# Will this change to a Trainium2 kernel pass its check?

The kernel runs 3 model parts in a row (unet, mamba780, pythia1b) on the 8 cores of one Trainium2 chip. It is written with Tile and Bass and kept as a source tree under src/, which a build step joins into one file. The check builds it, runs it in the instruction-level simulator with the race detector on, and compares the outputs with a reference. The source before the change passes.

## The change

~~~diff
--- a/src/mamba/config.py
+++ b/src/mamba/config.py
@@ -11,5 +11,5 @@
 }
 GA, TV, TP, PARAM_ROWS = 0, 12, 24, 32
 ORDER = (2, 0, 1)
-PG, Z, DT, U, WO, END = 32, 38, 44, 50, 56, 57
+PG, Z, DT, U, WO, END = 32, 38, 44, 51, 57, 58
 
--- a/src/mamba/weights.py
+++ b/src/mamba/weights.py
@@ -1,6 +1,6 @@
 from concourse import bass
 from src.common import stream
-from src.mamba.config import GA, PG, TP, TV
+from src.mamba.config import GA, PG, TP, TV, U
 def by_tiles(dst, src):
     head = src[0:1280].rearrange("(r x) c -> r x c", x=160)
     yield dst[:, 0:8], head[:, 0:128].rearrange("r x c -> x r c")
@@ -9,16 +9,19 @@
     yield dst[:, 10], src[1280:1408]
     yield dst[0:96, 11], src[1440:1536]
     yield dst[96:128, 11], src[1408:1440]
-def run(kit):
+def inputs(kit):
     m, ins, core = kit.m, kit.ins, kit.core["sync"]
-    u, at = ins["mamba780_w_u"], PG
+    at = PG
     for dst, src in (
-        (m["mpg"], u[:, 3072:3328]),
+        (m["mpg"], ins["mamba780_w_u"][:, 3072:3328]),
         (m["mz"][:, :, 0:384], ins["mamba780_w_z"]),
         (m["mz"][:, :, 384:390], ins["mamba780_w_dt"][:, bass.ds(core * 6, 6)]),
-        (m["mu"], u[:, bass.ds(core * 384, 384)]),
     ):
         at = stream.issue(kit, at, by_tiles(dst, src))
+    return at
+def rest(kit):
+    m, ins, core = kit.m, kit.ins, kit.core["sync"]
+    at = stream.issue(kit, U, by_tiles(m["mu"], ins["mamba780_w_u"][:, bass.ds(core * 384, 384)]))
     wo = ins["mamba780_w_o"].rearrange("(r p k) c -> p r (k c)", p=128, k=3)
     return stream.issue(kit, at, [(m["mwo"].rearrange("p (r k) c -> p r (k c)", k=3), wo)])
 PARAM_LOADS = 6 + 2 + 4
--- a/src/pythia/config.py
+++ b/src/pythia/config.py
@@ -17,5 +17,5 @@
 }
 PARAMS = (("g_a", 16), ("b_a", 16), ("g_m", 16), ("b_m", 16), ("b_o", 16), ("b_down", 16), ("b_up", 8))
 GA, BA, GM, BM, BO, BD, BU = 0, 16, 32, 48, 64, 80, 96
-K, V, QKV, UP, OUT, DOWN, END = 57, 58, 59, 62, 66, 67, 71
+K, V, QKV, UP, OUT, DOWN, END = 50, 58, 59, 62, 66, 67, 71
 
--- a/src/schedule.py
+++ b/src/schedule.py
@@ -19,9 +19,10 @@
     weights.projections(kit, "kq")
     stream.hold(kit, recv[2], 112)
     weights.projections(kit, "v")
-    at = mamba_weights.run(kit)
+    at = mamba_weights.inputs(kit)
+    pythia_weights.cache(kit, "pK", at)
     stream.hold(kit, recv[4], 16)
-    pythia_weights.cache(kit, "pK", at)
+    mamba_weights.rest(kit)
     stream.hold(kit, recv[5], 48)
     pythia_weights.cache(kit, "pV", V)
     pythia_weights.first(kit)
--- a/src/unet/conv.py
+++ b/src/unet/conv.py
@@ -9,18 +9,22 @@
 def bias(kit, out, row, cols, width, **flags):
     ones = kit.m["ones"][0 : row.shape[0], 0:1].to_broadcast([row.shape[0], width])
     return kit.nc.tensor.matmul(out, row[:, cols], ones, **flags)
-def part(kit, w, row, ps, lo, hi, tiles, residual, silu=None):
+def part(kit, w, row, ps, lo, hi, tiles, residual, silu=None, load=None):
     nc, m, s = kit.nc, kit.m, kit.s
     if tiles[0] == 0:
-        if silu is not None:
+        if load is not None:
             nc.tensor.wait_ge(s.act, silu + 1)
         bias(kit, ps, row, slice(0, 128), hi - lo, start=True, stop=False)
-    for t in tiles:
-        if silu is not None:
-            nc.tensor.wait_ge(s.act, silu + share.chunk(t))
-        for j, slot in enumerate(taps(t)):
-            stop = t == 9 and j == 2 and not residual
-            mm = nc.tensor.matmul(ps, w[:, slot, 0:128], m["hp"][:, t, 1 + lo + j : 1 + hi + j], start=False, stop=stop)
+    order = [(t, j) for t in tiles for j in range(3)] if load is None else [(t, j) for j in range(3) for t in tiles]
+    for t, j in order:
+        if load is not None:
+            if j == 0:
+                nc.tensor.wait_ge(s.act, silu + share.chunk(t))
+            if t in (0, 8):
+                at = load + 2 * j + t // 8
+                nc.tensor.wait_ge(s.ring[at % 8], 16 * (at // 8 + 1))
+        stop = (t, j) == (9, 2) and not residual
+        mm = nc.tensor.matmul(ps, w[:, taps(t)[j], 0:128], m["hp"][:, t, 1 + lo + j : 1 + hi + j], start=False, stop=stop)
     if residual and tiles[-1] == 9:
         for b in range(lo // 128, (hi + 127) // 128):
             a, z = max(lo, 128 * b), min(hi, 128 * b + 128)
@@ -50,9 +54,7 @@
     banks = [kit.ps[i] for i in BANKS[rnd - 1]]
     p0, p1, rem = banks[0][:, 0:cut], banks[2][:, 0 : 512 - cut], banks[3][0:32]
     pe.wait_ge(s.par[1], 112)
-    for i in range(6):
-        pe.wait_ge(s.ring[(load + i) % 8], 16 * ((load + i) // 8 + 1))
-    part(kit, w, row, p0, 0, cut, range(10), residual, n.act - 8).then_inc(s.pe)
+    part(kit, w, row, p0, 0, cut, range(10), residual, n.act - 8, load).then_inc(s.pe)
     rest(kit, w, banks[1], n.act - 4)
     part(kit, w, row, p1, cut, 512, range(4), residual)
     pe.wait_ge(s.dve, n.dve + 3)
--- a/src/unet/weights.py
+++ b/src/unet/weights.py
@@ -24,10 +24,10 @@
         loads.append((dst[:, 24 + 2 * j : 26 + 2 * j], rows[:, 128:160].rearrange("r (k t) c -> r k (t c)", t=2)))
     loads = [(d.rearrange("p t c -> p (t c)"), s) for d, s in loads]
     if at == C1:
-        at = stream.issue(kit, at, loads[:2])
+        at = stream.issue(kit, at, loads[:4])
         biases(kit)
         stream.hold(kit, kit.s.recv[0], 32)
-        loads = loads[2:]
+        loads = loads[4:]
     return stream.issue(kit, at, loads)
 def convs(kit):
     begin(kit)
~~~

## Review

The diff reorders the matmuls of part in src/unet/conv.py. This look starts from that hunk: what do taps, part and its callers do, which slots does each (t, j) read, and which waits stand before them?

~~~text
$ cat -n src/unet/conv.py | sed -n '1,80p'
1	from src.common import exchange, groupnorm, groups
2	from src.common import pe as pe_warm
3	from src.unet import share
4	from src.unet.config import B2, B3, C1, C2, EPS, G2, G3
5	BANKS = ((5, 6, 7, 0, 1), (2, 3, 4, 5, 6))
6	IDLE = (2, 7)
7	def taps(t):
8	    return [8 * j + t if t < 8 else 16 + 2 * j + t for j in range(3)]
9	def bias(kit, out, row, cols, width, **flags):
10	    ones = kit.m["ones"][0 : row.shape[0], 0:1].to_broadcast([row.shape[0], width])
11	    return kit.nc.tensor.matmul(out, row[:, cols], ones, **flags)
12	def part(kit, w, row, ps, lo, hi, tiles, residual, silu=None):
13	    nc, m, s = kit.nc, kit.m, kit.s
14	    if tiles[0] == 0:
15	        if silu is not None:
16	            nc.tensor.wait_ge(s.act, silu + 1)
17	        bias(kit, ps, row, slice(0, 128), hi - lo, start=True, stop=False)
18	    for t in tiles:
19	        if silu is not None:
20	            nc.tensor.wait_ge(s.act, silu + share.chunk(t))
21	        for j, slot in enumerate(taps(t)):
22	            stop = t == 9 and j == 2 and not residual
23	            mm = nc.tensor.matmul(ps, w[:, slot, 0:128], m["hp"][:, t, 1 + lo + j : 1 + hi + j], start=False, stop=stop)
24	    if residual and tiles[-1] == 9:
25	        for b in range(lo // 128, (hi + 127) // 128):
26	            a, z = max(lo, 128 * b), min(hi, 128 * b + 128)
27	            mm = nc.tensor.matmul(ps[:, a - lo : z - lo], m["xo"][:, b, 0:128], m["identb"][:, a % 128 : a % 128 + z - a], start=False, stop=z == hi)
28	    return mm
29	def rest(kit, w, ps, silu):
30	    nc, m, s = kit.nc, kit.m, kit.s
31	    i = 0
32	    for t in range(10):
33	        nc.tensor.wait_ge(s.act, silu + share.chunk(t))
34	        for j, slot in enumerate(taps(t)):
35	            g = groups.group(i)
36	            mm = nc.tensor.matmul(ps[g], w[:, slot, 128:160], m["hp"][:, t, 1 + j : 513 + j], start=i < 4, stop=i >= 26)
37	            i += 1
38	    mm.then_inc(s.pe)
39	def total(kit, row, out, residual):
40	    nc, m, s = kit.nc, kit.m, kit.s
41	    nc.tensor.matmul(out, m["sel4"], m["rp"], start=True, stop=False)
42	    for b in range(4 if residual else 0):
43	        nc.tensor.matmul(out[:, 128 * b : 128 * b + 128], m["xo"][:, b, 128:160], m["identb"], start=False, stop=False)
44	    bias(kit, out, row, slice(128, 160), 512, start=False, stop=True).then_inc(s.pe)
45	def run(kit, n, rnd, name, load, residual):
46	    nc, m, s = kit.nc, kit.m, kit.s
47	    v, pe, a, g = nc.vector, nc.tensor, nc.scalar, nc.gpsimd
48	    w, row = m[name], m[name.replace("c", "crow")]
49	    (_, cut), _ = share.parts(rnd)
50	    banks = [kit.ps[i] for i in BANKS[rnd - 1]]
51	    p0, p1, rem = banks[0][:, 0:cut], banks[2][:, 0 : 512 - cut], banks[3][0:32]
52	    pe.wait_ge(s.par[1], 112)
53	    for i in range(6):
54	        pe.wait_ge(s.ring[(load + i) % 8], 16 * ((load + i) // 8 + 1))
55	    part(kit, w, row, p0, 0, cut, range(10), residual, n.act - 8).then_inc(s.pe)
56	    rest(kit, w, banks[1], n.act - 4)
57	    part(kit, w, row, p1, cut, 512, range(4), residual)
58	    pe.wait_ge(s.dve, n.dve + 3)
59	    total(kit, row, rem, residual)
60	    part(kit, w, row, p1, cut, 512, range(4, 10), residual).then_inc(s.pe)
61	    pe_warm.warm(kit, IDLE[rnd - 1], 4)
62	    v.wait_ge(s.sent, n.sent)
63	    v.wait_ge(s.pe, n.pe + 1)
64	    v.tensor_copy(m["hs"][:, 0:cut], p0).then_inc(s.dve)
65	    v.bn_stats(m["bn"][:, 0, 0:6], p0).then_inc(s.dve)
66	    v.wait_ge(s.pe, n.pe + 2)
67	    v.tensor_copy(m["rp"], banks[1]).then_inc(s.dve)
68	    v.wait_ge(s.pe, n.pe + 3)
69	    v.tensor_copy(m["hr"], rem).then_inc(s.dve)
70	    v.bn_stats(m["bn"][0:32, 1, 0:6], rem).then_inc(s.dve)
71	    at = groupnorm.moments(kit, n._replace(dve=n.dve + 5), 1, 1).dve
72	    g.wait_ge(s.credit[0], 16 * rnd)
73	    g.wait_ge(s.dve, n.dve + 1)
74	    share.main(kit, rnd, 0)
75	    g.wait_ge(s.dve, n.dve + 4)
76	    share.rem(kit, rnd, 0)
77	    share.rem(kit, rnd, 1)
78	    a.wait_ge(s.sent, n.sent)
79	    a.wait_ge(s.pe, n.pe + 4)
80	    a.copy(m["hs"][:, cut:512], p1).then_inc(s.act)
~~~

taps in src/unet/conv.py lines 7-8 gives slots 8j to 8j+7 for tiles 0-7 and 24+2j, 25+2j for tiles 8-9; the changed waits use load+2j+t//8. From the diff's src/unet/weights.py hunk: in which order are the six loads issued, and what stands around the hold that moves from after two loads to after four?

~~~text
$ cat -n src/unet/weights.py | sed -n '1,60p'
1	from concourse import bass
2	from src.common import stream
3	from src.unet.config import C1, C2, HEAD_PARAMS, PARAMS, ROWS, WK, WQ, WV, X
4	def row(kit, name):
5	    vec = kit.ins["unet_" + name]
6	    return vec if len(vec.shape) == 2 else vec.unsqueeze(0)
7	def begin(kit):
8	    m = kit.m
9	    stream.issue(kit, X, [(m["xo"], kit.ins["unet_x"].rearrange("(b p) c -> p b c", p=128))])
10	    for i, name in enumerate(PARAMS):
11	        kit.nc.scalar.dma_start(out=m["urow"][i : i + 1], in_=row(kit, name)).then_inc(kit.s.par[0], 16)
12	def biases(kit):
13	    q, m = kit.nc.sync, kit.m
14	    for name, dst, i in ROWS:
15	        q.dma_start(out=m[dst][i : i + 1], in_=row(kit, name)).then_inc(kit.s.par[1], 16)
16	    for i, name in enumerate(HEAD_PARAMS):
17	        vec = kit.ins["unet_" + name].rearrange("(t k) -> t k", k=128)
18	        q.dma_start(out=m["hrow"][10 * i : 10 * i + 10], in_=vec).then_inc(kit.s.par[1], 16)
19	def conv(kit, name, at):
20	    dst, loads = kit.m[name], []
21	    for j in range(3):
22	        rows = kit.ins["unet_w_" + name][j].rearrange("(r x) c -> r x c", x=160)
23	        loads.append((dst[:, 8 * j : 8 * j + 8], rows[:, 0:128].rearrange("r (k t) c -> r k (t c)", t=8)))
24	        loads.append((dst[:, 24 + 2 * j : 26 + 2 * j], rows[:, 128:160].rearrange("r (k t) c -> r k (t c)", t=2)))
25	    loads = [(d.rearrange("p t c -> p (t c)"), s) for d, s in loads]
26	    if at == C1:
27	        at = stream.issue(kit, at, loads[:2])
28	        biases(kit)
29	        stream.hold(kit, kit.s.recv[0], 32)
30	        loads = loads[2:]
31	    return stream.issue(kit, at, loads)
32	def convs(kit):
33	    begin(kit)
34	    conv(kit, "c1", C1)
35	    for lane in range(3):
36	        stream.hold(kit, kit.s.recv[lane], 32)
37	    conv(kit, "c2", C2)
38	def heads(kit, name, at):
39	    core, loads = kit.core["sync"], []
40	    for lo, col in ((0, core * 128), (128, core // 4 * 128 + 1024)):
41	        dst = kit.m["w" + name][:, :, lo : lo + 128]
42	        rows = kit.ins["unet_w_" + name][:, bass.ds(col, 128)].rearrange("(r x) c -> r x c", x=160)
43	        loads.append((dst[:, 0:8], rows[:, 0:128].rearrange("r x c -> x r c")))
44	        loads += [(dst[:, 8 + a], rows[:, 128 + 16 * a : 144 + 16 * a]) for a in range(2)]
45	    return stream.issue(kit, at, loads)
46	def projections(kit, names):
47	    if "sync" not in kit.core:
48	        kit.core["sync"] = kit.nc.sync.partition_id()
49	    for name in names:
50	        at = heads(kit, name, {"k": WK, "q": WQ, "v": WV}[name])
51	    if "v" in names:
52	        src = kit.ins["unet_w_o"].rearrange("(t p) c -> p t c", p=128)
53	        stream.issue(kit, at, [(kit.m["wo"], src)])
~~~

The six loads are issued j by j, main slots then the two remainder slots, so load+2j+t//8 names the DMA of slot taps(t)[j] (src/unet/weights.py lines 21-24, src/unet/conv.py line 8). From stream.issue and stream.hold in those lines and the diff: who else issues, holds or waits on ring, and who reads the constants K, U, PG, WO, V?

~~~text
$ grep -rnE '\.ring\b|stream\.|def (issue|hold)|\b(END|PG|WO|C1|C2|WK|WQ|WV) ?(=|,)|\bring\b|\bWO\b|\bpythia_config|config\.(K|V|U|Z)\b' src
src/main.py:4:from src.pythia import config as pythia_config
src/main.py:7:    return {**unet_config.SHARDS, **mamba_config.SHARDS, **pythia_config.SHARDS}
src/mamba/proj.py:4:from src.mamba.config import DT, PG, U, Z
src/mamba/proj.py:10:        kit.nc.tensor.wait_ge(kit.s.ring[load % 8], 16 * (load // 8 + 1))
src/mamba/config.py:14:PG, Z, DT, U, WO, END = 32, 38, 44, 50, 56, 57
src/mamba/weights.py:3:from src.mamba.config import GA, PG, TP, TV
src/mamba/weights.py:21:        at = stream.issue(kit, at, by_tiles(dst, src))
src/mamba/weights.py:23:    return stream.issue(kit, at, [(m["mwo"].rearrange("p (r k) c -> p r (k c)", k=3), wo)])
src/mamba/out.py:4:from src.mamba.config import COLS, EPS, WO
src/mamba/out.py:20:    pe.wait_ge(s.ring[WO % 8], 16 * (WO // 8 + 1))
src/pythia/config.py:20:K, V, QKV, UP, OUT, DOWN, END = 57, 58, 59, 62, 66, 67, 71
src/pythia/attn.py:11:        pe.wait_ge(s.ring[load % 8], 16 * (load // 8 + 1))
src/pythia/attn.py:101:    nc.tensor.wait_ge(s.ring[V % 8], 16 * (V // 8 + 1))
src/pythia/weights.py:5:    return stream.issue(kit, at, [(kit.m[name], src.rearrange("b one r e -> r (b one) e"))])
src/pythia/weights.py:8:    loads = [(m["pqkv"][:, :, 256 * i : 256 * i + 256], stream.rows(ins["pythia1b_w_" + n])) for i, n in enumerate("qkv")]
src/pythia/weights.py:9:    at = stream.issue(kit, QKV, loads)
src/pythia/weights.py:10:    src = stream.rows(ins["pythia1b_w_up"])
src/pythia/weights.py:11:    return stream.issue(kit, at, [(m["pup"][:, 4 * i : 4 * i + 4], src[:, 4 * i : 4 * i + 4]) for i in range(4)])
src/pythia/weights.py:14:    down = stream.rows(ins["pythia1b_w_down"])
src/pythia/weights.py:15:    src = {"pwo": stream.rows(ins["pythia1b_w_o"]), "pdA": down[:, 0:2], "pdB": down[:, 2:3], "pdC": down[:, 3:5], "pdD": down[:, 5:8]}
src/pythia/weights.py:16:    return stream.issue(kit, at, [(m[name], src[name])])
src/pythia/ffn.py:9:        pe.wait_ge(s.ring[load % 8], 16 * (load // 8 + 1))
src/pythia/ffn.py:42:        pe.wait_ge(s.ring[load % 8], 16 * (load // 8 + 1))
src/pythia/ffn.py:50:    pe.wait_ge(s.ring[OUT % 8], 16 * (OUT // 8 + 1))
src/pythia/cache.py:5:    nc.tensor.wait_ge(s.ring[K % 8], 16 * (K // 8 + 1))
src/schedule.py:10:from src.pythia.config import END, OUT, V
src/schedule.py:18:    stream.hold(kit, recv[2], 64)
src/schedule.py:20:    stream.hold(kit, recv[2], 112)
src/schedule.py:23:    stream.hold(kit, recv[4], 16)
src/schedule.py:25:    stream.hold(kit, recv[5], 48)
src/schedule.py:47:        g.wait_ge(s.ring[i], 16 * ((END - 1 - i) // 8 + 1))
src/schedule.py:58:        stream.hold(kit, s.pe, turned)
src/schedule.py:62:            stream.hold(kit, s.pe, n.pe - proj.PE_END + group)
src/schedule.py:68:        stream.hold(kit, s.pe, qkv.pe)
src/common/kit.py:19:        self.ring = [tc.alloc_semaphore(f"ring{i}") for i in range(RING)]
src/common/stream.py:2:def hold(kit, sem, value):
src/common/stream.py:4:def issue(kit, first, loads, engine=None):
src/common/stream.py:5:    q, ring = engine or kit.nc.sync, kit.s.ring
src/common/stream.py:9:            q.wait_ge(ring[i % RING], 16 * (i // RING))
src/common/stream.py:10:        q.dma_start(out=dst, in_=src).then_inc(ring[i % RING], 16)
(59 lines in all)
~~~

From the diff's src/schedule.py hunk: what stands before and after the holds on recv[4] and recv[5], and which pythia and mamba calls follow?

~~~text
$ cat -n src/schedule.py | sed -n '1,70p'
1	from src.common import consts, pe, stream
2	from src.common.kit import N
3	from src.mamba import block, handover, out, prenorm, proj
4	from src.mamba import plan as mamba_plan
5	from src.mamba import weights as mamba_weights
6	from src.pythia import block as pythia_block
7	from src.pythia import cache, norm
8	from src.pythia import plan as pythia_plan
9	from src.pythia import weights as pythia_weights
10	from src.pythia.config import END, OUT, V
11	from src.unet import attn, conv, intake, output, weights
12	from src.unet import plan as unet_plan
13	GRANTS = 8
14	ROWS = [*consts.ROWS, *unet_plan.ROWS, *mamba_plan.ROWS, *pythia_plan.ROWS]
15	def early_loads(kit):
16	    recv = kit.s.recv
17	    weights.convs(kit)
18	    stream.hold(kit, recv[2], 64)
19	    weights.projections(kit, "kq")
20	    stream.hold(kit, recv[2], 112)
21	    weights.projections(kit, "v")
22	    at = mamba_weights.run(kit)
23	    stream.hold(kit, recv[4], 16)
24	    pythia_weights.cache(kit, "pK", at)
25	    stream.hold(kit, recv[5], 48)
26	    pythia_weights.cache(kit, "pV", V)
27	    pythia_weights.first(kit)
28	def unet(kit, n):
29	    n = consts.build(kit, n)
30	    early_loads(kit)
31	    n = intake.run(kit, n)
32	    n = conv.first(kit, n, mamba_weights.params)
33	    n = conv.second(kit, n, pythia_weights.parameters)
34	    n = attn.run(kit, n)
35	    pe.warm(kit, 2, 16)
36	    n = output.run(kit, n)
37	    return cache.turn(kit, n, range(6), (2, 6))
38	def settle(kit, n):
39	    g, s = kit.nc.gpsimd, kit.s
40	    for lane, count in ((5, 64), (6, 64), (7, 16)):
41	        g.wait_ge(s.recv[lane], count)
42	        g.sem_inc(s.rows, 1)
43	    g.wait_ge(s.recv[0], 128)
44	    g.wait_ge(s.sent, n.sent)
45	    g.wait_ge(s.gone, 16 * GRANTS)
46	    for i in range(8):
47	        g.wait_ge(s.ring[i], 16 * ((END - 1 - i) // 8 + 1))
48	    g.sem_inc(s.settled, 1)
49	def run(kit):
50	    s, m, done = kit.s, kit.m, {}
51	    with kit.tc.tile_critical(name="all", done=done):
52	        n = unet(kit, N())
53	        turned = n.pe
54	        n = norm.setup(kit, n, 4)
55	        n = prenorm.setup(kit, n)
56	        pe.warm(kit, 1, 12)
57	        n = block.project(kit, n)
58	        stream.hold(kit, s.pe, turned)
59	        at = pythia_weights.rest(kit, "pwo", OUT)
60	        at = pythia_weights.rest(kit, "pdB", at)
61	        for name, group in (("pdA", 8), ("pdC", 17)):
62	            stream.hold(kit, s.pe, n.pe - proj.PE_END + group)
63	            at = pythia_weights.rest(kit, name, at)
64	        n = block.scan(kit, n)
65	        values = n.pool - 5
66	        rows = n
67	        n, qkv = pythia_block.project(kit, n)
68	        stream.hold(kit, s.pe, qkv.pe)
69	        pythia_weights.rest(kit, "pdD", at)
70	        n = pythia_block.attend(kit, n, qkv, values)
~~~

The diff moves pK ahead of the recv[4] hold, which stands before it in src/schedule.py lines 23-24, and the indices 50, 51-56, 57, 58 stay consecutive after the change. Followed from the diff's tile names c1, pK, mu, mwo, hp, mz: where are these placed in memory, who lies on the same bytes, and which other lines name them?

~~~text
$ grep -rnE '"(c1|c2|pK|pV|mu|mwo|mz|mpg|hp)"|\[.?"?(alias|over|place)|def (place|plan|alloc|tile)|alloc_|tile\(|recv\[4\]|recv\[0\]' src
src/main.py:8:def tile_stack_unet_mamba780_pythia1b_kernel(tc, ins, outs):
src/mamba/proj.py:11:def tile(kit, bank, w, lo, xg_at=None):
src/mamba/proj.py:21:        mm = nc.tensor.matmul(kit.ps[Z_BANK[b]][:, 0:390], m["xg"][:, t, 128 * b : 128 * b + 128], m["mz"][:, t, 0:390], start=t == 0, stop=t == 11)
src/mamba/proj.py:39:    tile(kit, 0, m["mpg"], 0, xg_at)
src/mamba/proj.py:41:    tile(kit, 1, m["mpg"], 128)
src/mamba/proj.py:53:    tile(kit, 0, m["mu"], 0)
src/mamba/proj.py:60:    tile(kit, 1, m["mu"], 128)
src/mamba/proj.py:71:    tile(kit, 0, m["mu"], 256)
src/mamba/plan.py:7:    ("mz", 51200, (128, 12, 392), BF16, U_IN, M_PROJ),
src/mamba/plan.py:8:    ("mu", 60608, (128, 12, 384), BF16, U_IN, M_PROJ),
src/mamba/plan.py:9:    ("mpg", V, (128, 12, 256), BF16, U_IN, M_PROJ),
src/mamba/plan.py:10:    ("mwo", 76928, (128, 24, 192), BF16, U_IN, M_OUT),
src/mamba/weights.py:16:        (m["mpg"], u[:, 3072:3328]),
src/mamba/weights.py:17:        (m["mz"][:, :, 0:384], ins["mamba780_w_z"]),
src/mamba/weights.py:18:        (m["mz"][:, :, 384:390], ins["mamba780_w_dt"][:, bass.ds(core * 6, 6)]),
src/mamba/weights.py:19:        (m["mu"], u[:, bass.ds(core * 384, 384)]),
src/mamba/weights.py:23:    return stream.issue(kit, at, [(m["mwo"].rearrange("p (r k) c -> p r (k c)", k=3), wo)])
src/mamba/out.py:25:        mm = pe.matmul(ps, lhs, m["mwo"][:, k], start=k == 0, stop=k == 23)
src/pythia/final.py:18:    pe.wait_ge(s.recv[0], 128)
src/pythia/attn.py:106:            mm = nc.tensor.matmul(mix[:, at : at + 1], m["pV"][:, b, 128 * e : 128 * e + 128], m["pTb"][:, FIRST + b : FIRST + b + 1], start=True, stop=True)
src/pythia/plan.py:5:    ("pK", 86144, (128, 24, 256), BF16, U_IN, U_O),
src/pythia/plan.py:6:    ("pV", 98432, (128, 24, 256), BF16, U_IN, P_AT),
src/pythia/weights.py:4:    src = kit.ins["pythia1b_" + {"pK": "k_past", "pV": "v_past"}[name]]
src/pythia/cache.py:14:            mm = nc.tensor.transpose(ps[:, 128 * k : 128 * k + 128], m["pK"][:, b, 128 * e : 128 * e + 128], m["identb"])
src/schedule.py:23:    stream.hold(kit, recv[4], 16)
src/schedule.py:24:    pythia_weights.cache(kit, "pK", at)
src/schedule.py:26:    pythia_weights.cache(kit, "pV", V)
src/schedule.py:43:    g.wait_ge(s.recv[0], 128)
src/common/kit.py:17:        self.pe, self.act, self.dve, self.pool = (tc.alloc_semaphore(f"{n}_at") for n in ("pe", "act", "dve", "pool"))
src/common/kit.py:18:        self.par = [tc.alloc_semaphore(f"par{i}") for i in range(5)]
src/common/kit.py:19:        self.ring = [tc.alloc_semaphore(f"ring{i}") for i in range(RING)]
src/common/kit.py:20:        self.sent, self.gone, self.rows, self.settled = (tc.alloc_semaphore(n) for n in ("sent", "gone", "rows", "settled"))
src/common/kit.py:21:        self.recv = [tc.alloc_semaphore(f"recv{i}", fresh=True) for i in range(LANES)]
src/common/kit.py:22:        self.credit = [tc.alloc_semaphore(f"credit{i}", fresh=True) for i in range(4)]
src/common/arena.py:18:def place(nc, rows):
src/common/arena.py:20:    nc.alloc_sbuf_tensor("arena", [128, TOTAL], mybir.dt.uint8)
src/common/arena.py:21:    return {n: nc.alloc_sbuf_tensor_at(n, list(s), d, offset=BASE + o)[:] for n, o, s, d, _, _ in rows}
src/common/arena.py:23:    return [nc.alloc_psum_tensor(f"bank{i}", [128, 512], F32)[:] for i in range(8)]
src/unet/intake.py:10:    for ap in (m["mv"], m["hp"][:, :, 1:2], m["hp"][:, :, 514:515]):
src/unet/output.py:24:    pe.wait_ge(s.recv[4], 16)
(57 lines in all)
~~~

Lines now printed place pK at 86144-98432 (24*256*2 = 12288 bytes) with phase U_IN, mwo at 76928-86144, mu at 60608-69824, mz at 51200-60608 and mpg at V. src/schedule.py line 14 joins unet_plan's rows with those of consts, mamba and pythia: which U-Net tiles lie at 86144-98432, and in which phases, and where does c1 lie?

~~~text
$ cat -n src/unet/plan.py | sed -n '1,70p'
1	from src.common.arena import BF16, F32, U_AT, U_C1, U_C2, U_IN, U_O, U_QKV
2	D = 168064
3	E = D + 24576
4	ROWS = [
5	    ("c1", 0, (128, 30, 160), BF16, U_IN, U_C1),
6	    ("c2", 9600, (128, 30, 160), BF16, U_IN, U_C2),
7	    ("G", 19200, (128, 10, 512), BF16, U_IN, U_C2),
8	    ("wq", 30720, (128, 10, 256), BF16, U_IN, U_QKV),
9	    ("wk", 35840, (128, 10, 256), BF16, U_IN, U_QKV),
10	    ("wv", 40960, (128, 10, 256), BF16, U_IN, U_QKV),
11	    ("wo", 46080, (128, 10, 160), BF16, U_IN, U_O),
12	    ("xo", 49280, (128, 4, 160), BF16, U_IN, U_C2),
13	    ("hp", D, (128, 10, 516), BF16, U_IN, U_QKV),
14	    ("Gm", D + 10336, (128, 8, 640), BF16, U_QKV, U_O),
15	    ("hs", 29440, (128, 640), BF16, U_IN, U_O),
16	    ("hr", D + 21824, (32, 512), BF16, U_IN, U_O),
17	    ("hx", D + 22848, (128, 10, 128), BF16, U_QKV, U_QKV),
18	    ("x2", E + 864, (128, 512), F32, U_C2, U_O),
19	    ("x2r", E + 2912, (32, 512), F32, U_C2, U_O),
20	    ("rp", E + 4960, (128, 512), F32, U_C1, U_O),
21	    ("urow", E + 7008, (6, 160), BF16, U_IN, U_IN),
22	    ("crow1", E + 7328, (2, 160), BF16, U_IN, U_C1),
23	    ("crow2", E + 7648, (1, 160), BF16, U_IN, U_C2),
24	    ("urow_o", E + 7968, (1, 160), BF16, U_IN, U_O),
25	    ("hrow", E + 8288, (30, 128), BF16, U_IN, U_IN),
26	    ("pc", E + 8544, (128, 6, 2), F32, U_IN, U_C2),
27	    ("ph", E + 8608, (128, 30), F32, U_IN, U_IN),
28	    ("po", E + 8736, (128, 3, 2), F32, U_IN, U_AT),
29	    ("bn", E + 8768, (128, 2, 12), F32, U_IN, U_C2),
30	    ("mv", E + 8864, (128, 2, 3), F32, U_IN, U_C2),
31	    ("gs", E + 8896, (4, 4), F32, U_IN, U_C2),
32	    ("aff", E + 8928, (128, 3, 2, 2), F32, U_IN, U_C2),
33	    ("AF", E + 8992, (128, 3, 10, 2), F32, U_IN, U_QKV),
34	    ("q", 0, (128, 640), BF16, U_QKV, U_AT),
35	    ("km", 1280, (128, 2, 512), BF16, U_QKV, U_AT),
36	    ("va", 3328, (128, 4, 256), BF16, U_QKV, U_AT),
37	    ("p", 15360, (128, 10, 512), BF16, U_AT, U_AT),
38	    ("pT", 9472, (128, 4, 512), BF16, U_AT, U_AT),
39	    ("mixn", 13568, (128, 5, 128), BF16, U_AT, U_O),
40	    ("smax", 14848, (128, 40), F32, U_AT, U_AT),
41	]
~~~

src/unet/plan.py answers that no U-Net tile lies at 86144-98432: offsets end near 50560 or start at D = 168064, and c1 lies at 0-9600. The mamba, pythia and constants rows remain open. From src/mamba/plan.py lines 7-10 and src/pythia/plan.py lines 5-6: which other rows live in a U phase lie on pK, mu or mwo, and what is V?

~~~text
$ grep -rnE '^ +\("[A-Za-z0-9_]+", ([0-9]{5}|[A-CF-Z]).*, U_|^[A-Z](, [A-Z])* = |^[A-Z_0-9, ]+= range|^BASE|^TOTAL|^RING|^C1, |^[A-Z0-9, ]+C1|^ROWS' src
src/mamba/plan.py:2:D = 168064
src/mamba/plan.py:3:S = 5120
src/mamba/plan.py:4:V = 69824
src/mamba/plan.py:5:C = 209312
src/mamba/plan.py:6:ROWS = [
src/mamba/plan.py:7:    ("mz", 51200, (128, 12, 392), BF16, U_IN, M_PROJ),
src/mamba/plan.py:8:    ("mu", 60608, (128, 12, 384), BF16, U_IN, M_PROJ),
src/mamba/plan.py:9:    ("mpg", V, (128, 12, 256), BF16, U_IN, M_PROJ),
src/mamba/plan.py:10:    ("mwo", 76928, (128, 24, 192), BF16, U_IN, M_OUT),
src/mamba/plan.py:11:    ("G0", 30720, (128, 10, 512), BF16, U_O, M_SSD),
src/mamba/plan.py:23:    ("gob", 50912, (128, 3), BF16, U_IN, P_AT),
src/mamba/plan.py:24:    ("mrows", 50560, (128, 128), BF16, U_IN, M_PRE),
src/mamba/plan.py:28:    ("dtb", 50816, (128, 6), BF16, U_IN, M_PROJ),
src/mamba/plan.py:29:    ("alog", 50848, (128, 6), BF16, U_IN, M_PROJ),
src/mamba/plan.py:30:    ("skp", 50880, (128, 6), BF16, U_IN, P_AT),
src/mamba/plan.py:43:    ("trib", C + 96, (128, 128), BF16, U_IN, P_AT),
src/pythia/norm.py:6:R = slice(96, 128)
src/pythia/plan.py:2:C = 206848
src/pythia/plan.py:3:T = 40960
src/pythia/plan.py:4:ROWS = [
src/pythia/plan.py:5:    ("pK", 86144, (128, 24, 256), BF16, U_IN, U_O),
src/pythia/plan.py:6:    ("pV", 98432, (128, 24, 256), BF16, U_IN, P_AT),
src/pythia/plan.py:7:    ("pqkv", 110720, (128, 16, 768), BF16, U_IN, P_QKV),
src/pythia/plan.py:8:    ("pup", 135296, (128, 16, 1024), BF16, U_IN, P_FF),
src/pythia/plan.py:9:    ("KT", 15360, (128, 24, 2, 128), BF16, U_O, P_AT),
src/pythia/plan.py:15:    ("prows", C, (128, 128), BF16, U_IN, P_LN),
src/pythia/plan.py:16:    ("brow", C + 256, (1, 768), BF16, U_IN, P_QKV),
src/pythia/plan.py:17:    ("cs", C + 1792, (128, 2, 32), BF16, U_IN, P_QKV),
src/pythia/plan.py:18:    ("pp", C + 1920, (128, 112), F32, U_O, P_END),
src/pythia/plan.py:43:    ("bsum", C + 2368, (128, 16), F32, U_O, P_END),
src/schedule.py:14:ROWS = [*consts.ROWS, *unet_plan.ROWS, *mamba_plan.ROWS, *pythia_plan.ROWS]
src/common/kit.py:7:RING = 8
src/common/arena.py:3:BASE, TOTAL = 16512, 212800
src/common/consts.py:4:ROWS = [
src/common/consts.py:5:    ("identf", OFF, (128, 128), F32, U_IN, P_END),
src/common/consts.py:6:    ("identb", OFF + 512, (128, 128), BF16, U_IN, P_END),
src/common/consts.py:7:    ("tri", OFF + 768, (128, 128), F32, U_IN, P_END),
src/common/consts.py:8:    ("fence", OFF + 1280, (128, 128), BF16, U_IN, P_END),
src/common/consts.py:9:    ("ones", OFF + 1536, (128, 128), BF16, U_IN, P_END),
src/common/consts.py:10:    ("onesf", OFF + 1792, (128, 32), F32, U_IN, P_END),
(63 lines in all)
~~~

The printed rows with a numeric or offset start and a U phase show none overlapping pK, mu or mwo (mpg starts at V = 69824, pV at 98432). The order on recv[4] is open: before the change that hold stood directly before the pK load. From src/schedule.py line 23: which lanes are sent to, waited on or credited, and who calls the renamed loads?

~~~text
$ grep -rnE 'recv\[|recv\b.*lane|exchange\.[a-z]+\(|credit\[|settled|share\.(main|rem)\(|mamba_weights|lane=|LANE|gone\b|^C1|C1, |pythia_weights\.cache' src
src/mamba/proj.py:173:    exchange.grant(kit, 1, [kit.m["Y2"], kit.m["Y0"], kit.m["Y1"]])
src/mamba/proj.py:174:    exchange.grant(kit, 2, [kit.m["Z2"]])
src/mamba/handover.py:10:        nc.tensor.wait_ge(s.recv[6], 48)
src/mamba/block.py:21:    exchange.grant(kit, 3, [m["Z0"], m["Z1"]])
src/mamba/block.py:22:    exchange.grant(kit, 0, [m["GP"]])
src/mamba/ssd.py:6:LANE = {2: 3, 0: 4, 1: 2}
src/mamba/ssd.py:86:    g.wait_ge(s.credit[1], 32)
src/mamba/ssd.py:89:    exchange.send(kit, LANE[b], m[f"Y{b}"].bitcast(F32), ys[:, 0:386].bitcast(F32))
src/mamba/out.py:5:from src.mamba.ssd import LANE
src/mamba/out.py:7:ZLANE = {2: 5, 0: 6, 1: 7}
src/mamba/out.py:12:    v.wait_ge(s.recv[LANE[b]], GATHERED[b])
src/mamba/out.py:19:    pe.wait_ge(s.recv[LANE[b]], GATHERED[b])
src/mamba/out.py:30:    g.wait_ge(*((s.credit[2], 32) if b == 2 else (s.credit[3], 16)))
src/mamba/out.py:32:    exchange.send(kit, ZLANE[b], m[f"Z{b}"], m["yo"][:, b])
src/mamba/prenorm.py:33:        engine.wait_ge(s.recv[5], 48)
src/pythia/norm.py:23:        engine.wait_ge(s.recv[5], 64)
src/pythia/final.py:7:    g.wait_ge(s.credit[0], 48)
src/pythia/final.py:9:    exchange.send(kit, 0, m["GP"], m["part"].rearrange("p c t -> p (c t)"))
src/pythia/final.py:18:    pe.wait_ge(s.recv[0], 128)
src/schedule.py:5:from src.mamba import weights as mamba_weights
src/schedule.py:18:    stream.hold(kit, recv[2], 64)
src/schedule.py:20:    stream.hold(kit, recv[2], 112)
src/schedule.py:22:    at = mamba_weights.run(kit)
src/schedule.py:23:    stream.hold(kit, recv[4], 16)
src/schedule.py:24:    pythia_weights.cache(kit, "pK", at)
src/schedule.py:25:    stream.hold(kit, recv[5], 48)
src/schedule.py:26:    pythia_weights.cache(kit, "pV", V)
src/schedule.py:32:    n = conv.first(kit, n, mamba_weights.params)
src/schedule.py:41:        g.wait_ge(s.recv[lane], count)
src/schedule.py:43:    g.wait_ge(s.recv[0], 128)
src/schedule.py:45:    g.wait_ge(s.gone, 16 * GRANTS)
src/schedule.py:48:    g.sem_inc(s.settled, 1)
src/schedule.py:78:        done[s.settled, 1] = [ap for name, ap in m.items() if name not in ("y0n", "orow", "Z0", "Z1", "Z2")] + kit.ps
src/common/kit.py:8:LANES = 8
src/common/kit.py:20:        self.sent, self.gone, self.rows, self.settled = (tc.alloc_semaphore(n) for n in ("sent", "gone", "rows", "settled"))
src/common/kit.py:21:        self.recv = [tc.alloc_semaphore(f"recv{i}", fresh=True) for i in range(LANES)]
src/common/arena.py:5:(U_IN, U_C1, U_C2, U_QKV, U_AT, U_O, M_PRE, M_PROJ, M_SSD, M_OUT, P_LN, P_QKV, P_AT, P_FF, P_END) = range(15)
src/common/exchange.py:2:    kit.nc.gpsimd.remote_sem_update_broadcast(kit.s.credit[which], kit.s.gone, release=bufs)
src/common/exchange.py:4:    kit.nc.gpsimd.remote_dma_broadcast_einops(dst, src, remote_sem=kit.s.recv[lane], local_sem=kit.s.sent, repeat=pattern, sizes=sizes or None)
src/unet/intake.py:27:    share.rem(kit, 0, 0)
(69 lines in all)
~~~

The grep shows Y0 sent on recv[4] again (src/mamba/ssd.py lines 6 and 89), gated by credit[1], granted at src/mamba/proj.py line 173; mamba_weights.run appears in src/schedule.py line 22. From line 173: what has gpsimd waited for before that grant, and does it follow the mu matmuls whose loads now sit behind the recv[4] hold?

~~~text
$ cat -n src/mamba/proj.py | sed -n '98,176p'
98	    silu_conv(7, 6, 4)
99	    silu_gate(0)
100	    silu_gate(1)
101	    dve(5)
102	    a.activation(m["dl"], m["dx"], ACT.Abs).then_inc(s.act)
103	    a.wait_ge(s.act, n.act + 7)
104	    a.activation(m["dl"], m["dl"], ACT.Exp, scale=-1.0).then_inc(s.act)
105	    a.wait_ge(s.act, n.act + 8)
106	    a.activation(m["dl"], m["dl"], ACT.Ln, bias=1.0).then_inc(s.act)
107	    pe(10)
108	    a.copy(m["gT"].rearrange("p b t -> p (b t)"), kit.ps[7][:, 0:384]).then_inc(s.act)
109	    pe(11)
110	    a.copy(m["pn"].rearrange("p b c -> p (b c)"), kit.psb(5)[:, 0:256]).then_inc(s.act)
111	    flat = lambda name: m[name].rearrange("p b h -> p (b h)")
112	    dve(15)
113	    a.activation(flat("ec"), kit.ps[6][:, 32:50], ACT.Exp).then_inc(s.act)
114	    a.activation(flat("elr"), flat("lr"), ACT.Exp).then_inc(s.act)
115	    a.activation(flat("dte"), flat("dte"), ACT.Exp).then_inc(s.act)
116	    decay.exps(kit, n, 2, (15, 16), (3, 4))
117	    silu_conv(14, 2, 0)
118	    silu_conv(18, 1, 1)
119	    by_position(19, 2, 0)
120	    silu_conv(20, 5, 2)
121	    by_position(21, 1, 1)
122	    by_position(22, 5, 2)
123	def run_dve(kit, n):
124	    nc, m, s = kit.nc, kit.m, kit.s
125	    v = nc.vector
126	    pe, act = (lambda k: v.wait_ge(s.pe, n.pe + k)), (lambda k: v.wait_ge(s.act, n.act + k))
127	    def scaled(group, bank, k):
128	        pe(group)
129	        v.tensor_tensor(m["up"][:, k, 3:387], kit.ps[bank][:, 0:384], m["rbc"], ALU.mult).then_inc(s.dve)
130	    def step(b):
131	        pe(Z_PE[b])
132	        v.scalar_tensor_tensor(m["dx"][:, b], kit.ps[Z_BANK[b]][:, 384:390], m["rst"][:, b : b + 1], m["dtb"], ALU.mult, ALU.add).then_inc(s.dve)
133	    def factors(k, bank, group):
134	        pe(group)
135	        for b, dst, f in ((0, m["vde"][:, 0], "dte"), (1, m["vde"][:, 1], "dte"), (2, m["vdt"][:, 2], "dt")):
136	            out = dst[:, 128 * k : 128 * k + 128].rearrange("p (h e) -> p h e", h=2)
137	            val = kit.psb(bank)[:, 128 * b : 128 * b + 128].rearrange("p (h e) -> p h e", h=2)
138	            v.tensor_tensor(out, val, m[f][:, b, 2 * k : 2 * k + 2].unsqueeze(2).to_broadcast([128, 2, 64]), ALU.mult).then_inc(s.dve)
139	    act(1)
140	    scaled(1, 0, 3)
141	    step(2)
142	    scaled(3, 1, 4)
143	    step(0)
144	    step(1)
145	    act(9)
146	    v.scalar_tensor_tensor(m["dt"], m["dx"], 0.0, m["dl"], ALU.max, ALU.add).then_inc(s.dve)
147	    v.wait_ge(s.dve, n.dve + 6)
148	    v.tensor_tensor(m["dA"], m["dt"], m["aneg"].unsqueeze(1).to_broadcast([128, 3, 6]), ALU.mult).then_inc(s.dve)
149	    scaled(9, 0, 0)
150	    flat = lambda name: m[name].rearrange("p b h -> p (b h)")
151	    v.wait_ge(s.dve, n.dve + 7)
152	    v.tensor_copy(m["dAb"][:, 0], flat("dA")).then_inc(s.dve)
153	    v.wait_ge(s.dve, n.dve + 9)
154	    v.tensor_tensor(flat("dx"), flat("dA"), m["dAb"][:, 0], ALU.subtract).then_inc(s.dve)
155	    v.wait_ge(s.dve, n.dve + 10)
156	    v.tensor_copy(m["dAb"][:, 1], flat("dx")).then_inc(s.dve)
157	    scaled(12, 1, 1)
158	    pe(13)
159	    v.tensor_copy(flat("lr"), kit.ps[6][:, 0:18]).then_inc(s.dve)
160	    v.tensor_scalar_mul(flat("nlr"), kit.ps[6][:, 0:18], -1.0).then_inc(s.dve)
161	    v.wait_ge(s.dve, n.dve + 13)
162	    v.tensor_tensor(flat("dte"), kit.ps[6][:, 32:50], flat("lr"), ALU.subtract).then_inc(s.dve)
163	    act(14)
164	    v.tensor_tensor(m["dte"], m["dte"], m["dt"], ALU.mult).then_inc(s.dve)
165	    decay.links(kit, 2, 0, n.act + 14)
166	    scaled(17, 0, 2)
167	    v.wait_ge(s.dve, n.dve + 16)
168	    factors(0, 2, 19)
169	    factors(1, 1, 21)
170	    factors(2, 5, 22)
171	def run_pool(kit, n):
172	    kit.nc.gpsimd.wait_ge(kit.s.pe, n.pe + 20)
173	    exchange.grant(kit, 1, [kit.m["Y2"], kit.m["Y0"], kit.m["Y1"]])
174	    exchange.grant(kit, 2, [kit.m["Z2"]])
175	    for k in range(3):
176	        kit.nc.gpsimd.wait_ge(kit.s.act, n.act + (23, 25, 26)[k])
~~~

Lines 171-173 put the grant behind s.pe at n.pe + 20; whether mu's matmuls precede that count was not shown. From src/mamba/proj.py lines 10 and 53-71 of the earlier grep: which ring indices do the mu, mz and mpg matmuls wait on with U = 51, and which of them precede group 20 on the tensor engine?

~~~text
$ cat -n src/mamba/proj.py | sed -n '1,78p'
1	from src.common import exchange
2	from src.common.kit import ACT, ALU
3	from src.mamba import decay, prenorm
4	from src.mamba.config import DT, PG, U, Z
5	PE_END, ACT_END, DVE_END, POOL_END = 22, 26, 32, 3
6	Z_PE, Z_ACT, Z_DVE = {2: 4, 0: 6, 1: 8}, {2: 3, 0: 5, 1: 6}, {2: 2, 0: 4, 1: 5}
7	Z_BANK = {2: 2, 0: 3, 1: 4}
8	def weights(kit, first):
9	    for load in range(first, first + 6):
10	        kit.nc.tensor.wait_ge(kit.s.ring[load % 8], 16 * (load // 8 + 1))
11	def tile(kit, bank, w, lo, xg_at=None):
12	    nc, m, s = kit.nc, kit.m, kit.s
13	    for t in range(12):
14	        if xg_at is not None:
15	            nc.tensor.wait_ge(s.dve, xg_at + t)
16	        mm = nc.tensor.matmul(kit.ps[bank][:, 0:384], w[:, t, lo : lo + 128], m["xg"][:, t], start=t == 0, stop=t == 11)
17	    mm.then_inc(s.pe)
18	def gate(kit, b):
19	    nc, m = kit.nc, kit.m
20	    for t in range(12):
21	        mm = nc.tensor.matmul(kit.ps[Z_BANK[b]][:, 0:390], m["xg"][:, t, 128 * b : 128 * b + 128], m["mz"][:, t, 0:390], start=t == 0, stop=t == 11)
22	    mm.then_inc(kit.s.pe)
23	def conv(kit, bank, k):
24	    nc, m = kit.nc, kit.m
25	    for j in range(4):
26	        mm = nc.tensor.matmul(kit.ps[bank][:, 0:384], m["dg"][:, 4 * k + j], m["up"][:, k, j : j + 384], start=j == 0, stop=j == 3)
27	    mm.then_inc(kit.s.pe)
28	def turn(kit, bank, k, chunks):
29	    nc, m = kit.nc, kit.m
30	    for i, b in enumerate(chunks):
31	        mm = nc.tensor.transpose(kit.psb(bank)[:, 128 * i : 128 * i + 128], m["uS"][:, k, 128 * b : 128 * b + 128], m["identb"])
32	    mm.then_inc(kit.s.pe)
33	def run_pe(kit, n, xg_at):
34	    nc, m, s = kit.nc, kit.m, kit.s
35	    pe = nc.tensor
36	    act, dve = (lambda k: pe.wait_ge(s.act, n.act + k)), (lambda k: pe.wait_ge(s.dve, n.dve + k))
37	    weights(kit, PG)
38	    act(0)
39	    tile(kit, 0, m["mpg"], 0, xg_at)
40	    prenorm.row(kit, n._replace(pe=n.pe + 1))
41	    tile(kit, 1, m["mpg"], 128)
42	    weights(kit, Z)
43	    weights(kit, DT)
44	    gate(kit, 2)
45	    dve(1)
46	    conv(kit, 5, 3)
47	    gate(kit, 0)
48	    dve(3)
49	    act(1)
50	    conv(kit, 6, 4)
51	    gate(kit, 1)
52	    weights(kit, U)
53	    tile(kit, 0, m["mu"], 0)
54	    act(4)
55	    for b in range(3):
56	        part = slice(128 * b, 128 * b + 128)
57	        mm = pe.matmul(kit.ps[7][:, part], m["uS"][:, 3, part], m["uS"][:, 4, part], start=True, stop=True)
58	    mm.then_inc(s.pe)
59	    turn(kit, 5, 3, (0, 1))
60	    tile(kit, 1, m["mu"], 128)
61	    dve(7)
62	    flat = m["dA"].rearrange("p b h -> p (b h)")
63	    pe.matmul(kit.ps[6][:, 0:18], m["tri"], flat, start=True, stop=True)
64	    pe.matmul(kit.ps[6][:, 32:50], m["onesf"][:, 0:1].to_broadcast([128, 128]), flat, start=True, stop=True).then_inc(s.pe)
65	    dve(8)
66	    act(3)
67	    conv(kit, 2, 0)
68	    act(6)
69	    dve(11)
70	    decay.products(kit, (3, 4), 2)
71	    tile(kit, 0, m["mu"], 256)
72	    dve(12)
73	    conv(kit, 1, 1)
74	    act(21)
75	    turn(kit, 2, 0, (0, 1, 2))
76	    dve(23)
77	    act(11)
78	    conv(kit, 5, 2)
~~~

src/mamba/proj.py line 52 shows six waits from U before the mu matmuls and, in that order, before the count gpsimd awaits at line 172. Open from src/unet/conv.py lines 45-55 and the diff: which values do C1, C2 and load carry, who reads K, and does another place use the renamed run or part?

~~~text
$ grep -rnE '\bC1\b|\bC2\b|\bK\b|def chunk|return .*chunk|[^_]\bpart\(kit|mamba_weights\.(run|inputs|rest)|from src\.mamba\.weights|mamba import weights|wait_ge\(ring|WQ|n\.act - [48]' src
src/mamba/ssd.py:91:def chunk(kit, n, i, values_at):
src/mamba/prenorm.py:4:from src.mamba.weights import PARAM_LOADS
src/pythia/config.py:20:K, V, QKV, UP, OUT, DOWN, END = 57, 58, 59, 62, 66, 67, 71
src/pythia/cache.py:1:from src.pythia.config import K
src/pythia/cache.py:5:    nc.tensor.wait_ge(s.ring[K % 8], 16 * (K // 8 + 1))
src/schedule.py:5:from src.mamba import weights as mamba_weights
src/schedule.py:22:    at = mamba_weights.run(kit)
src/common/stream.py:9:            q.wait_ge(ring[i % RING], 16 * (i // RING))
src/unet/config.py:17:X, C1, C2, WK, WQ, WV, WO, END = 0, 1, 7, 13, 19, 25, 31, 32
src/unet/attn.py:4:from src.unet.config import BK, BQ, BV, WK, WQ, WV
src/unet/attn.py:36:    weights(WQ)
src/unet/attn.py:50:    weights(WQ + 3)
src/unet/conv.py:4:from src.unet.config import B2, B3, C1, C2, EPS, G2, G3
src/unet/conv.py:12:def part(kit, w, row, ps, lo, hi, tiles, residual, silu=None):
src/unet/conv.py:55:    part(kit, w, row, p0, 0, cut, range(10), residual, n.act - 8).then_inc(s.pe)
src/unet/conv.py:56:    rest(kit, w, banks[1], n.act - 4)
src/unet/conv.py:57:    part(kit, w, row, p1, cut, 512, range(4), residual)
src/unet/conv.py:60:    part(kit, w, row, p1, cut, 512, range(4, 10), residual).then_inc(s.pe)
src/unet/conv.py:93:    n = run(kit, n, 1, "c1", C1, False)
src/unet/conv.py:102:    n = run(kit, n, 2, "c2", C2, True)
src/unet/weights.py:3:from src.unet.config import C1, C2, HEAD_PARAMS, PARAMS, ROWS, WK, WQ, WV, X
src/unet/weights.py:26:    if at == C1:
src/unet/weights.py:34:    conv(kit, "c1", C1)
src/unet/weights.py:37:    conv(kit, "c2", C2)
src/unet/weights.py:50:        at = heads(kit, name, {"k": WK, "q": WQ, "v": WV}[name])
src/unet/share.py:8:def chunk(t):
~~~

C1 = 1 and C2 = 7 are passed as load (src/unet/conv.py lines 93 and 102), K is read in src/pythia/cache.py alone beside its definition, and run is called at src/schedule.py line 22. The recv[0] hold remains: where in src/unet/conv.py is credit granted, relative to the silu?

~~~text
$ cat -n src/unet/conv.py | sed -n '79,104p'
79	    a.wait_ge(s.pe, n.pe + 4)
80	    a.copy(m["hs"][:, cut:512], p1).then_inc(s.act)
81	    g.wait_ge(s.act, n.act + 1)
82	    share.main(kit, rnd, 1)
83	    v.wait_ge(s.act, n.act + 1)
84	    v.bn_stats(m["bn"][:, 0, 6:12], m["hs"][:, cut:512]).then_inc(s.dve)
85	    n = groupnorm.moments(kit, n._replace(pe=n.pe + 4, act=n.act + 1, dve=at + 1), 0, 2)
86	    gain, shift = ((G2, B2), (G3, B3))[rnd - 1]
87	    n = groupnorm.affine(kit, n, m["pc"][:, gain], m["pc"][:, shift], m["aff"][:, rnd], banks[4], EPS, IDLE[rnd - 1])
88	    pe_warm.warm(kit, IDLE[rnd - 1], 16)
89	    g.wait_ge(s.dve, n.dve)
90	    share.affine(kit, rnd)
91	    return n._replace(sent=n.sent + (144 if rnd == 2 else 96))
92	def first(kit, n, then):
93	    n = run(kit, n, 1, "c1", C1, False)
94	    then(kit)
95	    n = share.normalize(kit, n, 1)
96	    n = share.silu(kit, n, 1)
97	    kit.nc.gpsimd.wait_ge(kit.s.dve, n.dve)
98	    exchange.grant(kit, 0, [kit.m["G"]])
99	    return n
100	def second(kit, n, then):
101	    nc, m, s = kit.nc, kit.m, kit.s
102	    n = run(kit, n, 2, "c2", C2, True)
103	    (_, cut), _ = share.parts(2)
104	    banks = [kit.ps[i] for i in BANKS[1]]
~~~

src/unet/conv.py lines 92-99 show a grant on credit[0] written after the calls for c1's convolution and silu, behind a gpsimd wait on s.dve; the grant for round 1 was not in those lines, so how a remote round-1 increment of recv[0] stands to the sync hold stays open. Does the changed kernel pass the check?

## Verdict

1. The change loads pK (index 50) before the recv[4] hold, and mu (51-56) and mwo (57) after it; c1 issues four loads before the recv[0] hold; part's first pass runs tap by tap with separate load waits.
2. Slots: before, all six loads preceded the first matmul. taps gives 8j+t, or 24+2j for t = 8; src/unet/weights.py lines 21-24 issue these as load+2j and load+2j+1, exactly the new waits. The last waits precede rest and p1. Closed.
3. hp and PSUM: tap 0 visits ten tiles with their silu waits before taps 1 and 2; bias starts and (9, 2) stays the last tap matmul. Closed.
4. Memory: pK fills 86144-98432, between mwo's end 86144 and pV's start 98432; the printed U-phase rows do not overlap it. Closed.
5. Indices: 50, 51-56, 57, 58 are consecutive; K, U and WO match cache.py line 5, proj.py line 52 and out.py line 20. stream.py line 9 keeps each ring in turn. Closed.
6. recv[4], the weightiest: ssd.py line 89 sends on it again after credit[1]. The hold now precedes mu; proj.py line 52 waits for mu before the count at line 172, ahead of the grant. src/unet/output.py line 24 already waits on recv[4] before mu is needed, so a cycle is unlikely.
7. recv[0]: the hold still precedes loads 4 and 5, which p0 awaits. The first credit grant was not read, so this stays open, likely harmless.

Forecast: passes.

## The check

~~~text
tile_stack_unet_mamba780_pythia1b.py: 40 modules, 1896 lines
Relative error of output 0 in the simulator: 3.721e-03
Relative error of output 1 in the simulator: 5.279e-03
Relative error of output 2 in the simulator: 6.104e-03
1 passed
~~~

## What the pass rests on

The check passed, with relative errors up to 6.104e-03, so the open recv[0] question did not fail it. From the diff's src/unet/conv.py hunk: is the 2 * j term, which makes taps 1 and 2 wait for their own loads, the order that keeps these weights safe?

In part, the term 2 * j makes the tensor engine wait for the loads of each tap before that tap's first matmul and its tile 8. Without it, all taps wait again for load and load + 1, so c1's loads at indices 3 to 6 and the corresponding c2 loads have no ring wait in part or rest. The matmuls of taps 1 and 2 then read slots 8-23 and 26-29 without a wait on the ring semaphores of the loads that fill them. The race detector should report a data race on c1; an uninitialized read is possible if a load arrives late.

~~~diff
--- a/src/unet/conv.py
+++ b/src/unet/conv.py
@@ -21,7 +21,7 @@
             if j == 0:
                 nc.tensor.wait_ge(s.act, silu + share.chunk(t))
             if t in (0, 8):
-                at = load + 2 * j + t // 8
+                at = load + t // 8
                 nc.tensor.wait_ge(s.ring[at % 8], 16 * (at // 8 + 1))
         stop = (t, j) == (9, 2) and not residual
         mm = nc.tensor.matmul(ps, w[:, taps(t)[j], 0:128], m["hp"][:, t, 1 + lo + j : 1 + hi + j], start=False, stop=stop)
~~~

The build likely succeeds and the run fails with RaceCondition on c1, between a sync DMA write from src/unet/weights.py and a tap 1 or 2 matmul in part of src/unet/conv.py. An uninitialized read is less likely.

~~~text
tile_stack_unet_mamba780_pythia1b.py: 40 modules, 1896 lines
E   concourse.bass_interp.WorkerRaceCondition: Worker process crashed during simulation: 3 (exit code 1), 4 (exit code 1), 5 (exit code 1), 8 (exit code 1)
E   Worker 3 raised bass_rust.RaceCondition: Single-core race (core 2)
E   READ(timed_kernel/c1_106) without proper synchronization with prior op WRITE(timed_kernel/c1_106) that updates ring5 to 16, but this READ only waited on ring5 >= 0. The prior op is SDMA packets on HWDGE queue of SP (qSPDynamicHW) engines 0,1,2,3,4,5,6,7 (#12 on engine 0).
E   Prior Instruction I-291 :  SP DMACopy wait:S[recv0]>=32 out=[dt.bfloat16@timed_kernel/c1_106_set+2560:[[4800, 128], [1, 1], [1, 1280]]] in=[dt.bfloat16@unet_w_c1_set+409600:[[25600, 8], [1280, 16], [1, 1280]]] queue=qSPDynamicHW mode=Copy oob_is_err=True cce_op=AluOpType.bypass single_packet=False ant_dge_precooked=False  update:S[ring5]+=16 layer=timed_kernel
E   Current Instruction I-598 :  PE Matmult wait:S[ring1]>=16 out=[dt.float32@bank5_set:[[512, 128], [1, 254]]] in=[dt.bfloat16@timed_kernel/hp_114_set+3:[[5160, 128], [1, 254]], dt.bfloat16@timed_kernel/c1_106_set+2560:[[4800, 128], [1, 128]]] start_tensor_calc=False stop_tensor_calc=False tile_size=(128, 128) tile_position=(0, 0)  layer=timed_kernel
E   Prior WRITE AP: PhysicalAccessPattern(ap=[[4800, 128], [1, 1], [1, 1280]], offset=2560, dtype=dt.bfloat16, dynamic_ap_info=None, memref='timed_kernel/c1_106', memsetref='timed_kernel/c1_106_set', shape_register=None, bass_ap=None)
E   Current READ AP: PhysicalAccessPattern(ap=[[4800, 128], [1, 128]], offset=2560, dtype=dt.bfloat16, dynamic_ap_info=None, memref='timed_kernel/c1_106', memsetref='timed_kernel/c1_106_set', shape_register=None, bass_ap=None)
E   Shadow view of prior WRITE:177
E   Shadow view of current READ:255
E   Prior Instruction Traceback:
E     File "test_sim_stack_unet_mamba780_pythia1b.py", line 1161, in test_tile_stack_unet_mamba780_pythia1b
E       _rtest()
E     File "test_sim_stack_unet_mamba780_pythia1b.py", line 867, in test_tile_stack_unet_mamba780_pythia1b
E       _ret = tile_stack_unet_mamba780_pythia1b_kernel(tc, ins, outs)
E     File "src/main.py:10, in tile_stack_unet_mamba780_pythia1b_kernel
E       schedule__run(kit)
E     File "src/schedule.py:53, in schedule__run
E       n = schedule__unet(kit, common_kit__N())
E     File "src/schedule.py:31, in schedule__unet
E       schedule__early_loads(kit)
E     File "src/schedule.py:17, in schedule__early_loads
E       unet_weights__convs(kit)
E     File "src/unet/weights.py:34, in unet_weights__convs
E       unet_weights__conv(kit, "c1", unet_config__C1)
E     File "src/unet/weights.py:31, in unet_weights__conv
E       return common_stream__issue(kit, at, loads)
E     File "src/common/stream.py:10, in common_stream__issue
E       q.dma_start(out=dst, in_=src).then_inc(ring[i % common_kit__RING], 16)
E   Current Instruction Traceback:
E     File "test_sim_stack_unet_mamba780_pythia1b.py", line 1161, in test_tile_stack_unet_mamba780_pythia1b
E       _rtest()
E     File "test_sim_stack_unet_mamba780_pythia1b.py", line 867, in test_tile_stack_unet_mamba780_pythia1b
E       _ret = tile_stack_unet_mamba780_pythia1b_kernel(tc, ins, outs)
E     File "src/main.py:10, in tile_stack_unet_mamba780_pythia1b_kernel
E       schedule__run(kit)
E     File "src/schedule.py:53, in schedule__run
E       n = schedule__unet(kit, common_kit__N())
E     File "src/schedule.py:33, in schedule__unet
E       n = unet_conv__first(kit, n, mamba_weights__params)
E     File "src/unet/conv.py:95, in unet_conv__first
...
E     File "src/unet/conv.py:27, in unet_conv__part
E       mm = nc.tensor.matmul(ps, w[:, unet_conv__taps(t)[j], 0:128], m["hp"][:, t, 1 + lo + j : 1 + hi + j], start=False, stop=stop)
E   caused by RuntimeError: in instruction I-598: OpDebugInfo(OpDebugInfoData { op_name: None, tensorizer_id: None, filename: Some("tile_stack_unet_mamba780_pythia1b.py"), lineno: Some(1497), bass_funcname: Some("unet_conv__part"), kernel_name: Some("test_tile_stack_unet_mamba780_pythia1b:timed_kernel"), 
E   (The other workers' errors are in this exception's `raised`, and on stderr.)
1 failed
~~~

## Why

In src/unet/weights.py, c1's six loads are issued tap by tap. In its first pass, the changed part (src/unet/conv.py) waits at tiles 0 and 8 of each tap on the ring semaphore of load + 2 * j + t // 8, the load of those slots. Removing 2 * j gave RaceCondition: worker 3, core 2, reported a c1 matmul reading slot 16 (tap 2) that had waited on ring5 only for 0, while that slot's load raises ring5 to 16. The printed error names no tap 1 read; the other waits, c2 and the moved loads and holds are not isolated. With each first-pass matmul behind a wait for its slot's load, the check passed; with all taps waiting on tap 0's loads, it failed.

Read before the verdict: src/unet/conv.py:1-80, src/unet/weights.py:1-60, src/schedule.py:1-70, src/unet/plan.py:1-70, src/mamba/proj.py:98-176, src/mamba/proj.py:1-78, src/unet/conv.py:79-104.
